# Will this change to a Trainium2 kernel pass its check?

The kernel runs 3 model parts in a row (unet, mamba780, pythia1b) on the 8 cores of one Trainium2 chip. It is written with Tile and Bass and kept as a source tree under src/, which a build step joins into one file. The check builds it, runs it in the instruction-level simulator with the race detector on, and compares the outputs with a reference. The source before the change passes.

## The change

~~~diff
--- a/src/mamba/gate.py
+++ b/src/mamba/gate.py
@@ -1,8 +1,12 @@
 from src.common.kernel import ACT, ALU, BF
 from src.mamba.config import MINE
-def silu(k, c, bank):
+def copy_z(k, c, bank):
     k.act.wait_ge(k.sem("mj.pe"), 9 - c)
-    k.act.activation(k.sb["sz"][:, c], bank[:, 0:MINE], ACT.Silu, scale=k.sb["rst"][:, c : c + 1]).then_inc(k.sem("mg.ac"), 1)
+    k.act.wait_ge(k.sem("mn.pool"), 1)
+    k.act.activation(k.sb["sz"][:, c], bank[:, 0:MINE], ACT.Identity, scale=k.sb["rst"][:, c : c + 1]).then_inc(k.sem("mg.z"), 1)
+def silu(k, c):
+    k.act.wait_ge(k.sem("mg.z"), 3 - c)
+    k.act.activation(k.sb["sz"][:, c], k.sb["sz"][:, c], ACT.Silu).then_inc(k.sem("mg.ac"), 1)
 def gate(k, c, bank):
     s, v, a = k.sb, k.dve, k.act
     v.wait_ge(k.sem("ms.pe"), 10 - 2 * c)
--- a/src/mamba/plan.py
+++ b/src/mamba/plan.py
@@ -25,8 +25,7 @@
     ("dx", (P, 18), F32), ("dl", (P, 18), F32), ("dt", (P, 18), F32), ("da", (P, 18), F32), ("na", (P, 6), F32), ("nrl", (P, 18), F32),
     ("tot", (P, 18), F32), ("er", (P, 18), F32), ("de", (P, 18), F32), ("et", (P, 18), F32), ("ssq", (P, 3), F32),
     ("ssg", (P, 8, 3), F32), ("rs", (P, 3), F32), ("rs24", (24, 1), F32), ("selx", (P, 4, OUT_B), F32)])
-EARLY = UNET_LOADS
-FIRST = EARLY + 1
+FIRST = UNET_LOADS
 L_Z, L_ZX, L_U, L_UX, L_BC, L_BCX, L_DT, L_DTX, L_O = range(FIRST, FIRST + 9)
 LOADS = FIRST + 9
 def _rows(dst, src):
--- a/src/pythia/plan.py
+++ b/src/pythia/plan.py
@@ -1,6 +1,7 @@
 from src.common.arena import pack
 from src.common.kernel import BF, F32, P
-from src.mamba.plan import EARLY, LOADS as MAMBA_LOADS
+from src.mamba.plan import LOADS as MAMBA_LOADS
+from src.unet.plan import EARLY
 from src.pythia.config import CHUNKS, HEAD, NROWS, OWN, TOK, UP
 PLAN = pack("PK", 0, [("kT", (P, 2, TOK, 128), BF), ("pwq", (P, CHUNKS, HEAD), BF), ("pwk", (P, CHUNKS, HEAD), BF), ("pwv", (P, CHUNKS, HEAD), BF),
                       ("vp", (P, TOK, HEAD), BF)])
@@ -17,7 +18,7 @@
 PLAN += pack("MA", 7680, [("rv", (P, 8, 2 * TOK), F32), ("y2row", (TOK, 2048), BF), ("po", (P, CHUNKS, TOK), F32), ("ysl", (P, 2, TOK), F32),
                           ("y2s", (TOK, HEAD), BF), ("lnst", (TOK, 24), F32), ("lnmv", (TOK, 2), F32), ("lnr", (TOK, 1), F32), ("smx", (TOK, 4), F32)])
 L_KP = EARLY
-L_Q, L_K, L_V, L_VP, L_UP0, L_UP1, L_PO, L_DN0, L_DN1 = range(MAMBA_LOADS, MAMBA_LOADS + 9)
+L_K, L_Q, L_V, L_VP, L_UP0, L_UP1, L_PO, L_DN0, L_DN1 = range(MAMBA_LOADS, MAMBA_LOADS + 9)
 def _thirds(dst, src, cuts):
     return [(dst[:, a:b], src[:, a:b]) for a, b in zip(cuts, cuts[1:])]
 def _rows(x):
--- a/src/schedule.py
+++ b/src/schedule.py
@@ -17,39 +17,41 @@
     load.vectors(k)
     k.act.wait_ge(arrival(k, 0, "B"), 16)
     prep.dmas(k)
-    p_prep.dmas(k)
     conv.convolve1(k)
     after_gather(k, 0)
-    stream.issue(k, unet.L_C2, weights[unet.L_C2 : unet.L_KS])
+    stream.issue(k, unet.L_C2, weights[unet.L_C2 : unet.EARLY])
+    stream.issue(k, pythia.L_KP, pythia.early(k))
     conv.block2(k)
     prep.columns(k, k.ps[7])
     prep.diagonals(k)
-    k.pe.wait_ge(k.sem("un.h"), 2)
-    p_prep.columns(k, k.ps[1])
     after_gather(k, 1)
-    stream.issue(k, unet.L_KS, weights[unet.L_KS :])
-    stream.issue(k, pythia.L_KP, pythia.early(k))
+    stream.issue(k, unet.L_KS, weights[unet.EARLY :])
+    inputs = mamba.loads(k)
+    stream.issue(k, mamba.L_Z, inputs[0:2])
     conv.convolve2(k)
     conv.block3(k)
-    k.pe.wait_ge(k.sem("pp.dv"), 1)
-    p_prep.keys(k, (k.ps[0], k.ps[1]))
-    k.pe.wait_ge(k.sem("pk.ac"), 6)
+    p_prep.dmas(k)
     after_gather(k, 2)
-    stream.issue(k, mamba.FIRST, mamba.loads(k))
+    stream.issue(k, mamba.L_U, inputs[2:])
     stream.issue(k, mamba.L_O, mamba.output_loads(k))
+    stream.issue(k, pythia.L_K, pythia.resident(k, "k"))
     attention.run(k)
     conv.send(k, 3, "gB", 256)
     prep.gains(k)
     prep.repeats(k)
+    k.pe.wait_ge(k.sem("un.h"), 8)
+    p_prep.columns(k, k.ps[5])
+    p_prep.keys(k, (k.ps[0], k.ps[1]))
     after_gather(k, 3)
     stream.issue(k, pythia.L_Q, pythia.resident(k, "q"))
     output.project(k)
 def mamba_layer(k, y0):
     b = k.ps
     after_gather(k, 4)
-    stream.issue(k, pythia.L_K, pythia.resident(k, "kvp"))
+    stream.issue(k, pythia.L_V, pythia.resident(k, "vp"))
     stream.issue(k, pythia.L_UP0, pythia.up(k, 0))
     stream.issue(k, pythia.L_UP1, pythia.up(k, 1))
+    k.pe.wait_ge(k.sem("pk.ac"), 6)
     output.turn_rows(k)
     norm.squares(k)
     proj.begin(k)
@@ -66,34 +68,43 @@
     decay.cumulate(k, b[0])
     for x in range(2):
         m_conv.scale(k, x)
-    for g, m in ((0, 1), (1, 2)):
-        decay.fades(k, g, (b[7], b[0])[g % 2])
+    for m in (1, 2):
         proj.channels(k, b[3 + m], 384 + 128 * m)
+    decay.fades(k, 0, b[7])
+    proj.gate(k, b[6], 2, "mn.dv", 2)
+    gate.copy_z(k, 2, b[6])
     for x in (3, 4):
         m_conv.scale(k, x)
-    for g, tiles in ((2, (0, 1)), (3, (2,)), (4, (3, 4))):
-        decay.fades(k, g, (b[7], b[0])[g % 2])
-        for x in tiles:
-            m_conv.taps(k, x)
+    decay.fades(k, 1, b[0])
+    m_conv.taps(k, 0)
+    m_conv.taps(k, 1)
+    proj.gate(k, b[6], 1, "mg.z", 1)
+    decay.fades(k, 2, b[7])
+    gate.copy_z(k, 1, b[6])
+    m_conv.taps(k, 2)
+    decay.fades(k, 3, b[0])
+    proj.gate(k, b[6], 0, "mg.z", 2)
+    gate.copy_z(k, 0, b[6])
+    decay.fades(k, 4, b[7])
+    m_conv.taps(k, 3)
+    m_conv.taps(k, 4)
     load_table(k, SILU)
     for x in range(5):
         m_conv.activate(k, x)
-    proj.gate(k, b[6], 2, "mn.dv", 2)
+    m_output.residual24(k, b[0])
+    k.pe.wait_ge(k.sem("mg.z"), 3)
+    m_output.residual(k, b[6])
+    k.sp.wait_ge(k.sem("mo.xp"), 1)
+    k.sp.wait_ge(k.sem("mj.pe"), 9)
+    weights = pythia.last(k)
+    stream.issue(k, pythia.L_PO, weights[0:2])
     ssd.link(k, b[7])
     ssd.turn(k)
-    proj.gate(k, b[1], 1, "mc.ac", 1)
-    m_output.residual24(k, b[0])
-    m_output.residual(k, b[3])
-    weights = pythia.last(k)
     ssd.values(k)
-    proj.gate(k, b[2], 0, "mc.ac", 2)
-    k.sp.wait_ge(k.sem("mo.xp"), 1)
-    k.sp.wait_ge(k.sem("mj.pe"), 9)
-    stream.issue(k, pythia.L_PO, weights[0:2])
-    gate.silu(k, 2, b[6])
+    gate.silu(k, 2)
     ssd.states(k, b[7], b[0])
-    for i, bank in ((1, b[1]), (0, b[2])):
-        gate.silu(k, i, bank)
+    for c in (1, 0):
+        gate.silu(k, c)
     ssd.inside(k, 2, b[4])
     ssd.carried(k, 2, b[7])
     gate.gate(k, 2, b[4])
@@ -102,23 +113,23 @@
     ssd.inside(k, 0, b[3])
     gate.turn(k, 2, b[6])
     ssd.carried_dve(k, 1, b[0])
+    on_rank0_wait(k, "un.rows", got)
     gate.send24(k)
     for c, bank, out in ((1, b[5], b[1]), (0, b[3], b[2])):
         gate.gate(k, c, bank)
         gate.turn(k, c, out)
     k.pe.wait_ge(k.sem("mg.out"), 1)
     m_output.last24(k, b[4])
+    p_prep.gains(k)
+    k.sp.wait_ge(k.sem("un.own"), 16)
     m_output.hand_over(k)
-    p_prep.gains(k)
-    k.pool.wait_ge(k.sem("mo.r"), 32)
-    gate.send(k)
-    k.sp.wait_ge(k.sem("mo.r"), 32)
-    stream.issue(k, pythia.L_DN1, weights[2:])
-    k.sp.wait_ge(k.sem("un.own"), 16)
-    on_rank0_wait(k, "un.rows", got)
 def pythia_layer(k, y1):
     b = k.ps
     load_table(k, EXP)
+    k.pool.wait_ge(k.sem("mo.r"), 32)
+    gate.send(k)
+    k.sp.wait_ge(k.sem("mg.r"), 32)
+    stream.issue(k, pythia.L_DN1, pythia.last(k)[2:])
     p_output.begin(k)
     p_norm.statistics(k)
     p_norm.turn(k, "xh", b[3], "pn.dv", 7)
--- a/src/unet/output.py
+++ b/src/unet/output.py
@@ -5,12 +5,17 @@
 from src.unet.plan import L_O
 def project(k):
     pe, v, s, o, y, g, vec = k.pe, k.dve, k.sb, k.sem("un.o"), k.sem("un.y"), k.sb["gB"], k.sb["vec"]
-    for piece, value in (("A", 32), ("F", 64), ("B", 32)):
-        pe.wait_ge(arrival(k, 3, piece), value)
+    def part(chunks, a, b, first, last):
+        for ch in chunks:
+            mm = pe.matmul(k.ps[2][:, a:b], s["wo"][:, ch, 0:128], g[:, ch, COL + a : COL + b], start=(first and ch == 0), stop=(last and ch == 7), skip_group_check=True)
+        return mm
     pe.wait_ge(ring(k, L_O), TURN * (L_O // RING + 1))
-    for ch in range(CHUNKS):
-        mm = pe.matmul(k.ps[2][:], s["wo"][:, ch, 0:128], g[:, ch, COL : COL + 512], start=(ch == 0), stop=(ch == 9))
-    mm.then_inc(o, 1)
+    pe.wait_ge(arrival(k, 3, "A"), 32)
+    part(range(8), 0, 256, True, False)
+    pe.wait_ge(arrival(k, 3, "F"), 64)
+    part((8, 9), 0, 512, False, False)
+    pe.wait_ge(arrival(k, 3, "B"), 32)
+    part(range(8), 256, 512, False, True).then_inc(o, 1)
     for ch in range(CHUNKS):
         for j in range(4):
             at = COL + 128 * j
--- a/src/unet/plan.py
+++ b/src/unet/plan.py
@@ -53,8 +53,8 @@
     ("ptc", (P, 4, 512), BF, "MA", 12288),
     ("yT", (P, CHUNKS, 384), BF, "YT", 0),
 ]
-L_C1, L_C2, L_Q, L_QS, L_K, L_KS, L_V, L_VS, L_O = 0, 3, 6, 7, 8, 9, 10, 11, 12
-LOADS = 13
+L_C1, L_C2, L_Q, L_QS, L_K, EARLY, L_KS, L_V, L_VS, L_O = 0, 3, 6, 7, 8, 9, 10, 11, 12, 13
+LOADS = 14
 def _rows(dst, src):
     by = src.rearrange("(r q) n -> r q n", q=160)
     return [(dst[:, 0:8], src.rearrange("(r q) n -> q r n", q=160)[0:128])] + [(dst[:, 8 + h], by[:, 128 + h : 160 : 2]) for h in range(2)]
@@ -71,6 +71,6 @@
     last = w["o"].rearrange("(k q) n -> k q n", q=320)[:, 128:192].rearrange("k (x h) n -> k x (h n)", h=2)
     wo = s["wo"]
     out.append([(wo[:, 0:8:2], by[0:128]), (wo[:, 1:8:2], by[192:320]), (wo[:, 8:10].rearrange("p h n -> p (h n)"), last)])
-    assert len(out) == LOADS
+    assert len(out) == LOADS - 1
     return out
 
~~~

## Review

The change itself moves weight loads, gate projections and early pythia preparation. This look asks in what order the old schedule in src/schedule.py issues loads and pythia preparation.

~~~text
$ cat -n src/schedule.py | sed -n '1,80p'
1	from src.common import arena, stream
2	from src.common.exchange import PIECES, arrival, on_rank0_wait, sends_done
3	from src.common.kernel import BF
4	from src.common.tables import EXP, GELU, SILU, load_table
5	from src.mamba import conv as m_conv, decay, gate, norm, output as m_output, plan as mamba, prep, proj, ssd
6	from src.pythia import attention as p_attention, ffn, norm as p_norm, output as p_output, plan as pythia, prep as p_prep, qkv as p_qkv
7	from src.unet import attention, conv, load, output, plan as unet
8	def after_gather(k, n):
9	    k.sp.wait_ge(arrival(k, n, "B"), 16 * (n // 2 + 1))
10	def unet_layer(k):
11	    load.dmas(k)
12	    weights = unet.loads(k)
13	    stream.issue(k, 0, weights[0 : unet.L_C2])
14	    load.turn(k)
15	    prep.columns_begin(k)
16	    conv.block1(k)
17	    load.vectors(k)
18	    k.act.wait_ge(arrival(k, 0, "B"), 16)
19	    prep.dmas(k)
20	    p_prep.dmas(k)
21	    conv.convolve1(k)
22	    after_gather(k, 0)
23	    stream.issue(k, unet.L_C2, weights[unet.L_C2 : unet.L_KS])
24	    conv.block2(k)
25	    prep.columns(k, k.ps[7])
26	    prep.diagonals(k)
27	    k.pe.wait_ge(k.sem("un.h"), 2)
28	    p_prep.columns(k, k.ps[1])
29	    after_gather(k, 1)
30	    stream.issue(k, unet.L_KS, weights[unet.L_KS :])
31	    stream.issue(k, pythia.L_KP, pythia.early(k))
32	    conv.convolve2(k)
33	    conv.block3(k)
34	    k.pe.wait_ge(k.sem("pp.dv"), 1)
35	    p_prep.keys(k, (k.ps[0], k.ps[1]))
36	    k.pe.wait_ge(k.sem("pk.ac"), 6)
37	    after_gather(k, 2)
38	    stream.issue(k, mamba.FIRST, mamba.loads(k))
39	    stream.issue(k, mamba.L_O, mamba.output_loads(k))
40	    attention.run(k)
41	    conv.send(k, 3, "gB", 256)
42	    prep.gains(k)
43	    prep.repeats(k)
44	    after_gather(k, 3)
45	    stream.issue(k, pythia.L_Q, pythia.resident(k, "q"))
46	    output.project(k)
47	def mamba_layer(k, y0):
48	    b = k.ps
49	    after_gather(k, 4)
50	    stream.issue(k, pythia.L_K, pythia.resident(k, "kvp"))
51	    stream.issue(k, pythia.L_UP0, pythia.up(k, 0))
52	    stream.issue(k, pythia.L_UP1, pythia.up(k, 1))
53	    output.turn_rows(k)
54	    norm.squares(k)
55	    proj.begin(k)
56	    got = output.send_rows(k, y0)
57	    proj.dt(k, b[0])
58	    proj.channels(k, b[3], 384)
59	    norm.sums(k, b[7])
60	    for x in range(2):
61	        proj.channels(k, b[1 + x], 768 + 128 * x)
62	    norm.spread(k, b[6])
63	    decay.steps(k, b[0])
64	    m_conv.pad(k)
65	    m_conv.scale(k, 2)
66	    decay.cumulate(k, b[0])
67	    for x in range(2):
68	        m_conv.scale(k, x)
69	    for g, m in ((0, 1), (1, 2)):
70	        decay.fades(k, g, (b[7], b[0])[g % 2])
71	        proj.channels(k, b[3 + m], 384 + 128 * m)
72	    for x in (3, 4):
73	        m_conv.scale(k, x)
74	    for g, tiles in ((2, (0, 1)), (3, (2,)), (4, (3, 4))):
75	        decay.fades(k, g, (b[7], b[0])[g % 2])
76	        for x in tiles:
77	            m_conv.taps(k, x)
78	    load_table(k, SILU)
79	    for x in range(5):
80	        m_conv.activate(k, x)
~~~

This look asks where src/mamba/plan.py puts the z weights and other inputs, since loads 14 and 15 now go out after the second gather instead of after the third.

~~~text
$ cat -n src/mamba/plan.py | sed -n '1,61p'
1	from concourse import bass
2	from src.common.arena import pack
3	from src.common.kernel import BF, F32, P
4	from src.mamba.config import BC, CHUNKS, DT, EXTRA, MINE, OUT, OUT_A, OUT_B, U, WIDTH, Z
5	from src.unet.plan import LOADS as UNET_LOADS
6	KC = CHUNKS + EXTRA
7	PLAN = pack("CONST", 4096, [("tri", (P, 128), F32), ("ones_f", (P, 128), F32), ("mask4", (P, 512), BF), ("mask_f", (P, 512), F32)])
8	PLAN += pack("MW", 0, [("win", (P, KC, WIDTH), BF)])
9	PLAN += pack("CONST", 1632, [("tri_bf", (P, 128), BF), ("dah", (P, 18), BF), ("dal", (P, 18), BF), ("gT24", (P, 3, 24), BF)])
10	PLAN += pack("MO", 0, [("wom", (P, 24, OUT), BF)])
11	PLAN += pack("UG", 0, [("G", (P, 24, 384), BF)])
12	PLAN += pack("UA", 6400, [
13	    ("E", (P, 18, 128), BF), ("vald", (P, 3, MINE), BF), ("vald2", (P, 2, MINE), BF), ("S1", (P, MINE), BF), ("S2", (P, MINE), BF),
14	    ("ysum", (P, 2, MINE), F32)])
15	PLAN += pack("UA", 19456, [("wcol", (P, 10), BF), ("sel", (P, 4, OUT_B), BF)])
16	PLAN += pack("UG", 18432, [
17	    ("link", (P, 384), BF), ("put2", (P, 2, 128), BF), ("y1a", (P, 3, OUT_A), BF), ("y1b", (P, 3, OUT_B), BF), ("xb", (P, 3, OUT_B), BF),
18	    ("G24", (P, 24, 24), BF), ("ssg24", (24, 8), F32), ("y24", (24, OUT), BF), ("x24", (24, OUT), BF)])
19	PLAN += pack("MA", 0, [("sq", (P, CHUNKS, 384), BF)])
20	PLAN += pack("MA", 0, [("sz", (P, 3, MINE), BF), ("mg", (P, 3, MINE), BF), ("gT", (P, 3, 384), BF), ("sqj", (P, MINE), BF)])
21	PLAN += pack("MA", 7680, [("Rb", (P, 384), F32), ("uS", (P, 5, 392), BF), ("valT", (P, 3, 384), BF), ("putT", (P, 384), BF), ("getT", (P, 384), BF)])
22	PLAN += pack("MA", 16992, [
23	    ("dg", (P, 20, 128), BF), ("dskip", (P, 3, 128), BF), ("mvrow", (17, 128), BF), ("trow", (4, 640), BF), ("brow3", (1, 18), BF),
24	    ("gcol", (P, 17), F32), ("tapc", (P, 20), F32), ("b18", (P, 18), F32), ("skc", (P, 3), F32), ("rst", (P, 3), F32),
25	    ("dx", (P, 18), F32), ("dl", (P, 18), F32), ("dt", (P, 18), F32), ("da", (P, 18), F32), ("na", (P, 6), F32), ("nrl", (P, 18), F32),
26	    ("tot", (P, 18), F32), ("er", (P, 18), F32), ("de", (P, 18), F32), ("et", (P, 18), F32), ("ssq", (P, 3), F32),
27	    ("ssg", (P, 8, 3), F32), ("rs", (P, 3), F32), ("rs24", (24, 1), F32), ("selx", (P, 4, OUT_B), F32)])
28	EARLY = UNET_LOADS
29	FIRST = EARLY + 1
30	L_Z, L_ZX, L_U, L_UX, L_BC, L_BCX, L_DT, L_DTX, L_O = range(FIRST, FIRST + 9)
31	LOADS = FIRST + 9
32	def _rows(dst, src):
33	    by = src.rearrange("(r q) n -> r q n", q=160)
34	    return [(dst[:, 0:8], src.rearrange("(r q) n -> q r n", q=160)[0:128])] + [(dst[:, 8 + h], by[:, 128 + h : 160 : 2]) for h in range(2)]
35	def _extra(dst, src):
36	    last = src[1408:1440].rearrange("(c h) n -> c h n", h=2)
37	    return [(dst[:, 10], src[1280:1408]), (dst[0:96, 11], src[1440:1536]), (dst[0:16, 12:14], last)]
38	def loads(k):
39	    win, w = k.sb["win"], {x: k.ins[f"mamba780_w_{x}"] for x in ("z", "u", "dt")}
40	    mine = w["u"][:, bass.ds(k.rank(k.sp) * MINE, MINE)]
41	    out = []
42	    for at, n, src in ((Z, MINE, w["z"]), (U, MINE, mine), (BC, 256, w["u"][:, 3072:3328]), (DT, 6, w["dt"])):
43	        out += [_rows(win[:, :, at : at + n], src[0:1280]), _extra(win[:, :, at : at + n], src)]
44	    return out
45	def output_loads(k):
46	    w, rank = k.sb["wom"], k.rank(k.sp)
47	    by = k.ins["mamba780_w_o"].rearrange("(k p) n -> p k n", p=128)
48	    a, b = by[:, :, bass.ds(rank * OUT_A, OUT_A)], by[:, :, bass.ds(rank * OUT_B + 1280, OUT_B)]
49	    return [[(w[:, 0:12, 0:OUT_A], a[:, 0:12]), (w[:, 12:24, 0:OUT_A], a[:, 12:24]), (w[:, :, OUT_A:OUT], b)]]
50	def vectors(k):
51	    s, ins = k.sb, {x: k.ins[f"mamba780_{x}"] for x in ("g_a", "taps", "dt_bias", "a_log", "skip", "g_o")}
52	    g, r = ins["g_a"], s["mvrow"]
53	    by = g[0:1280].rearrange("(r q) -> r q", q=160)
54	    out = [(r[0:8, :], by[:, 0:128], False)]
55	    out += [(r[8 + h : 9 + h, :].rearrange("o (r c) -> o r c", r=8), by[:, 128 + h : 160 : 2].unsqueeze(0), True) for h in range(2)]
56	    out += [(r[10:11, :], g[1280:1408].unsqueeze(0), False), (r[11:12, 0:96], g[1440:1536].unsqueeze(0), False)]
57	    out += [(r[12 + h : 13 + h, 0:16], g[1408 + h : 1440 : 2].unsqueeze(0), True) for h in range(2)]
58	    out += [(r[14:17, :], ins["g_o"].rearrange("(m p) -> m p", p=128), False)]
59	    mine = ins["taps"][:, bass.ds(k.rank(k.act) * MINE, MINE)]
60	    out += [(s["trow"][:, 0:384], mine, False), (s["trow"][:, 384:640], ins["taps"][:, 3072:3328], False)]
61	    return out + [(s["brow3"][:, 6 * i : 6 * i + 6], ins[x].unsqueeze(0), False) for i, x in enumerate(("dt_bias", "a_log", "skip"))]
~~~

The change moves residual24 and residual among the gate steps. This look asks which banks, waits and increments src/mamba/output.py uses there, for mo.xp and the new bank 6.

~~~text
$ cat -n src/mamba/output.py | sed -n '1,78p'
1	from src.common.exchange import to_rank0
2	from src.common.kernel import ALU, AXIS, BF
3	from src.common.stream import RING, TURN, ring
4	from src.mamba.config import EPS, INNER, OUT, OUT_A, OUT_B
5	from src.mamba.plan import L_O
6	PICK = (0, 1, 8, 9)
7	def residual(k, bank):
8	    s, pe = k.sb, k.pe
9	    for c in range(3):
10	        for i, ch in enumerate(PICK):
11	            mm = pe.matmul(bank[:, OUT_B * c : OUT_B * c + OUT_B], s["yT"][:, ch, 128 * c : 128 * c + 128], s["sel"][:, i], start=(i == 0), stop=(i == 3))
12	    mm.then_inc(k.sem("mo.xp"), 1)
13	    k.dve.wait_ge(k.sem("mo.xp"), 1)
14	    k.dve.tensor_copy(s["xb"][:].rearrange("p c n -> p (c n)"), bank[:, 0 : 3 * OUT_B]).then_inc(k.sem("mo.x"), 1)
15	def residual24(k, bank):
16	    s, pe, b, eye = k.sb, k.pe, bank[:].bitcast(BF), k.sb["eye_bf"]
17	    pe.transpose(b[0:24, 0:128], s["x0"][:, 360:384], eye[:])
18	    pe.transpose(b[0:24, 128:160], s["x1"][64:96, 104:128], eye[64:96, 64:96])
19	    for i, ch in enumerate(PICK):
20	        mm = pe.matmul(bank[0:24, 128 : 128 + OUT_B], s["yT"][:, ch, 360:384], s["sel"][:, i], start=(i == 0), stop=(i == 3))
21	    mm.then_inc(k.sem("mo.pe24"), 1)
22	    v = k.dve
23	    v.wait_ge(k.sem("mo.pe24"), 1)
24	    v.tensor_copy(s["x24"][:, 0:OUT_A], b[0:24, 0:OUT_A])
25	    v.tensor_copy(s["x24"][:, OUT_A:OUT], bank[0:24, 128 : 128 + OUT_B]).then_inc(k.sem("mo.dv24"), 1)
26	def scale(k, out, sums, dv, value, pool):
27	    v = k.dve
28	    v.tensor_reduce(out, sums, AXIS.X, ALU.add).then_inc(dv, 1)
29	    v.wait_ge(dv, value - 1)
30	    v.tensor_scalar(out, out, 1.0 / INNER, EPS, ALU.mult, ALU.add).then_inc(dv, 1)
31	    k.pool.wait_ge(dv, value)
32	    k.pool.tensor_tensor(out, out, k.sb["neghalf"][0 : out.shape[0], 0:1], ALU.pow).then_inc(pool, 1)
33	def last24(k, bank):
34	    s, pe, v = k.sb, k.pe, k.dve
35	    pe.wait_ge(ring(k, L_O), TURN * (L_O // RING + 1))
36	    pe.wait_ge(k.sem("mg.r24"), 32)
37	    for kk in range(24):
38	        mm = pe.matmul(bank[0:24, 0:OUT], s["G24"][:, kk], s["wom"][:, kk], start=(kk == 0), stop=(kk == 23))
39	    mm.then_inc(k.sem("mo.pe24"), 1)
40	    v.wait_ge(k.sem("mg.r24"), 32)
41	    scale(k, s["rs24"][:], s["ssg24"][:], k.sem("mo.dv24"), 3, k.sem("mo.pool24"))
42	    v.wait_ge(k.sem("mo.pool24"), 1)
43	    v.wait_ge(k.sem("mo.pe24"), 2)
44	    v.scalar_tensor_tensor(s["y24"][:], bank[0:24, 0:OUT], s["rs24"][:], s["x24"][:], ALU.mult, ALU.add).then_inc(k.sem("mo.dv24"), 1)
45	def hand_over(k):
46	    p, x, y = k.pool, k.sb["xrow"], k.sb["y24"]
47	    p.wait_ge(k.sem("mo.dv24"), 4)
48	    how = dict(remote_sem=k.sem("mo.r"), local_sem=k.sem("mg.l"), repeat="R p c -> S p (R c)")
49	    p.remote_dma_broadcast_einops(x[:, 0 : 8 * OUT_A], y[:, 0:OUT_A], **how)
50	    p.remote_dma_broadcast_einops(x[:, 8 * OUT_A :], y[:, OUT_A:OUT], **how)
51	def block_scale(k, c):
52	    k.dve.wait_ge(k.sem("mg.r"), 32)
53	    scale(k, k.sb["rs"][:, c : c + 1], k.sb["ssg"][:, :, c], k.sem("mo.dv"), 6 - 2 * c, k.sem("mo.pool"))
54	def project(k, c, bank):
55	    s, pe = k.sb, k.pe
56	    pe.wait_ge(k.sem("mg.r"), 32)
57	    for kk in range(24):
58	        mm = pe.matmul(bank[:, 0:OUT], s["G"][:, kk, 128 * c : 128 * c + 128], s["wom"][:, kk], start=(kk == 0), stop=(kk == 23))
59	    mm.then_inc(k.sem("mo.pe"), 1)
60	def evacuate(k, c, bank):
61	    s, v, n = k.sb, k.dve, 3 - c
62	    rs = s["rs"][:, c : c + 1]
63	    v.wait_ge(k.sem("mo.x"), 1)
64	    v.wait_ge(k.sem("mo.pool"), n)
65	    v.wait_ge(k.sem("mo.pe"), n)
66	    v.scalar_tensor_tensor(s["y1a"][:, c], bank[:, 0:OUT_A], rs, s["xt"][:, c], ALU.mult, ALU.add)
67	    v.scalar_tensor_tensor(s["y1b"][:, c], bank[:, OUT_A:OUT], rs, s["xb"][:, c], ALU.mult, ALU.add).then_inc(k.sem("mo.y"), 1)
68	def rows(k, dram):
69	    a, b = k.sb["y1a"][:], k.sb["y1b"][:]
70	    out = dram.rearrange("(i p) c -> p i c", p=128)
71	    first = 8 * OUT_A
72	    def moves(r):
73	        return [(out[:, :, OUT_A * r : OUT_A * r + OUT_A], a), (out[:, :, first + OUT_B * r : first + OUT_B * r + OUT_B], b)]
74	    k.pool.wait_ge(k.sem("mo.y"), 3)
75	    k.sp.wait_ge(k.sem("mo.y"), 3)
76	    for dst, src in moves(0):
77	        k.sp.dma_start(out=dst, in_=src).then_inc(k.sem("mo.own"), 16)
78	    return to_rank0(k, moves, "mo.rows")
~~~

The plan placed sz and sq both at MA 0. This look asks which engine writes and reads sq in src/mamba/norm.py, who writes rst, and who raises mn.pool and mn.dv.

~~~text
$ cat -n src/mamba/norm.py | sed -n '1,34p'
1	from src.common.exchange import arrival
2	from src.common.kernel import ACT, ALU
3	from src.mamba.config import CH, CHUNKS, EPS
4	GATHER = 4
5	SPLIT = (("mn.sqd", range(0, 6)), ("mn.sqa", range(6, 10)))
6	def squares(k):
7	    y, sq = k.sb["yT"], k.sb["sq"]
8	    for eng in (k.dve, k.act):
9	        for piece, value in (("A", 48), ("F", 96), ("B", 48)):
10	            eng.wait_ge(arrival(k, GATHER, piece), value)
11	    for ch in SPLIT[0][1]:
12	        k.dve.tensor_tensor(sq[:, ch], y[:, ch], y[:, ch], ALU.mult).then_inc(k.sem("mn.sqd"), 1)
13	    for ch in SPLIT[1][1]:
14	        k.act.activation(sq[:, ch], y[:, ch], ACT.Square).then_inc(k.sem("mn.sqa"), 1)
15	def sums(k, bank):
16	    s, pe, v, tp, dv = k.sb, k.pe, k.dve, k.sem("mn.pe"), k.sem("mn.dv")
17	    for name, chunks in SPLIT:
18	        pe.wait_ge(k.sem(name), len(chunks))
19	    for i in range(3):
20	        for ch in range(CHUNKS):
21	            mm = pe.matmul(bank[:, i : i + 1], s["sq"][:, ch, 128 * i : 128 * i + 128], s["wcol"][:, ch : ch + 1], start=(ch == 0), stop=(ch == 9))
22	    mm.then_inc(tp, 1)
23	    v.wait_ge(tp, 1)
24	    v.tensor_scalar(s["rst"][:], bank[:, 0:3], 1.0 / CH, EPS, ALU.mult, ALU.add).then_inc(dv, 1)
25	    k.pool.wait_ge(dv, 1)
26	    k.pool.tensor_tensor(s["rst"][:], s["rst"][:], s["neghalf"][:, 0:3], ALU.pow).then_inc(k.sem("mn.pool"), 1)
27	def spread(k, bank):
28	    s, pe, tp = k.sb, k.pe, k.sem("mn.pe")
29	    pe.wait_ge(k.sem("mn.pool"), 1)
30	    for i in range(3):
31	        mm = pe.matmul(bank[:, 128 * i : 128 * i + 128], s["rst"][:, i : i + 1].to_broadcast([128, 128]), s["eye"][:])
32	    mm.then_inc(tp, 1)
33	    k.dve.wait_ge(tp, 2)
34	    k.dve.tensor_copy(s["Rb"][:], bank[:, 0:384]).then_inc(k.sem("mn.dv"), 1)
~~~

The gate projections are moved ahead and share bank 6. This look asks how src/mamba/proj.py counts mj.pe and what proj.gate does with its semaphore name and value.

~~~text
$ cat -n src/mamba/proj.py | sed -n '1,23p'
1	from src.common.exchange import arrival
2	from src.mamba.config import CHUNKS, DT, MINE, WIDTH, Z
3	from src.mamba.norm import GATHER
4	def begin(k):
5	    for piece, value in (("A", 48), ("F", 96), ("B", 48)):
6	        k.pe.wait_ge(arrival(k, GATHER, piece), value)
7	    k.pe.wait_ge(k.sem("mp.w"), 14)
8	    k.pe.wait_ge(k.sem("un.y"), 4)
9	def dt(k, bank):
10	    s, pe = k.sb, k.pe
11	    for i in range(3):
12	        for ch in range(CHUNKS):
13	            mm = pe.matmul(bank[:, 6 * i : 6 * i + 6], s["yT"][:, ch, 128 * i : 128 * i + 128], s["win"][:, ch, DT:WIDTH], start=(ch == 0), stop=(ch == 9))
14	    mm.then_inc(k.sem("mj.pe"), 1)
15	def channels(k, bank, first):
16	    for ch in range(CHUNKS):
17	        mm = k.pe.matmul(bank[:, 0:384], k.sb["win"][:, ch, first : first + 128], k.sb["yT"][:, ch], start=(ch == 0), stop=(ch == 9))
18	    mm.then_inc(k.sem("mj.pe"), 1)
19	def gate(k, bank, i, sem, value):
20	    k.pe.wait_ge(k.sem(sem), value)
21	    for ch in range(CHUNKS):
22	        mm = k.pe.matmul(bank[:, 0:384], k.sb["yT"][:, ch, 128 * i : 128 * i + 128], k.sb["win"][:, ch, Z : Z + MINE], start=(ch == 0), stop=(ch == 9))
23	    mm.then_inc(k.sem("mj.pe"), 1)
~~~

The fades are interleaved with the gate copies on the scalar engine. This look asks how src/mamba/decay.py waits between engines and which banks and semaphores the fades use.

~~~text
$ cat -n src/mamba/decay.py | sed -n '1,59p'
1	from src.common.kernel import ACT, ALU
2	def blocks(ap):
3	    return ap.rearrange("p (c h) -> p c h", c=3)
4	def steps(k, bank):
5	    s, v, a, dv, ac = k.sb, k.dve, k.act, k.sem("md.dv"), k.sem("md.ac")
6	    a.wait_ge(k.sem("mp.dv"), 5)
7	    a.activation(s["na"][:], s["b18"][:, 6:12], ACT.Exp).then_inc(ac, 1)
8	    v.wait_ge(k.sem("mj.pe"), 1)
9	    v.wait_ge(k.sem("mn.pool"), 1)
10	    v.tensor_tensor(blocks(s["dx"][:]), blocks(bank[:, 0:18]), s["rst"][:].unsqueeze(2).to_broadcast([128, 3, 6]), ALU.mult).then_inc(dv, 1)
11	    v.wait_ge(dv, 1)
12	    v.tensor_tensor(blocks(s["dx"][:]), blocks(s["dx"][:]), s["b18"][:, 0:6].unsqueeze(1).to_broadcast([128, 3, 6]), ALU.add).then_inc(dv, 1)
13	    a.wait_ge(dv, 2)
14	    a.activation(s["dl"][:], s["dx"][:], ACT.Abs).then_inc(ac, 1)
15	    a.wait_ge(ac, 2)
16	    a.activation(s["dl"][:], s["dl"][:], ACT.Exp, scale=-1.0).then_inc(ac, 1)
17	    a.wait_ge(ac, 3)
18	    a.activation(s["dl"][:], s["dl"][:], ACT.Ln, bias=1.0).then_inc(ac, 1)
19	    v.wait_ge(ac, 4)
20	    v.scalar_tensor_tensor(s["dt"][:], s["dx"][:], 0.0, s["dl"][:], ALU.max, ALU.add).then_inc(dv, 1)
21	    v.wait_ge(dv, 3)
22	    na = s["na"][:].unsqueeze(1).to_broadcast([128, 3, 6])
23	    v.scalar_tensor_tensor(blocks(s["da"][:]), blocks(s["dt"][:]), -1.0, na, ALU.mult, ALU.mult).then_inc(dv, 1)
24	    v.wait_ge(dv, 4)
25	    v.tensor_copy(s["dah"][:], s["da"][:]).then_inc(dv, 1)
26	    v.wait_ge(dv, 5)
27	    v.tensor_tensor(s["dal"][:], s["da"][:], s["dah"][:], ALU.subtract).then_inc(dv, 1)
28	def cumulate(k, bank):
29	    s, pe, v, a, dv, ac = k.sb, k.pe, k.dve, k.act, k.sem("md.dv"), k.sem("md.ac")
30	    pe.wait_ge(dv, 4)
31	    pe.matmul(bank[:, 0:18], s["tri"][:], s["da"][:])
32	    pe.matmul(bank[:, 18:36], s["ones_f"][:], s["da"][:]).then_inc(k.sem("md.pe"), 1)
33	    v.wait_ge(k.sem("md.pe"), 1)
34	    v.tensor_scalar(s["nrl"][:], bank[:, 0:18], -1.0, None, ALU.mult).then_inc(dv, 1)
35	    v.tensor_copy(s["tot"][:], bank[:, 18:36]).then_inc(dv, 1)
36	    v.wait_ge(dv, 8)
37	    v.tensor_tensor(s["de"][:], s["tot"][:], s["nrl"][:], ALU.add).then_inc(dv, 1)
38	    a.wait_ge(dv, 9)
39	    a.activation(s["er"][:], s["nrl"][:], ACT.Exp, scale=-1.0).then_inc(ac, 1)
40	    a.activation(s["de"][:], s["de"][:], ACT.Exp).then_inc(ac, 1)
41	    a.activation(s["et"][:], s["tot"][:], ACT.Exp).then_inc(ac, 1)
42	def fades(k, g, bank):
43	    s, pe, a, fp, fa = k.sb, k.pe, k.act, k.sem("mf.pe"), k.sem("mf.ac")
44	    n = 4 if g < 4 else 2
45	    if g == 0:
46	        pe.wait_ge(k.sem("md.dv"), 9)
47	    elif g >= 2:
48	        pe.wait_ge(fa, 4 * (g - 1))
49	    pe.matmul(bank[:, 0 : 128 * n], s["eye_bf"][:], s["mask4"][:, 0 : 128 * n], start=True, stop=False)
50	    for i in range(n):
51	        q = 4 * g + i
52	        for term in ("dah", "dal"):
53	            mm = pe.matmul(bank[:, 128 * i : 128 * i + 128], s[term][:, q : q + 1].to_broadcast([128, 128]), s["tri_bf"][:], start=False,
54	                           stop=(i == n - 1 and term == "dal"))
55	    mm.then_inc(fp, 1)
56	    a.wait_ge(fp, g + 1)
57	    for i in range(n):
58	        q = 4 * g + i
59	        a.activation(s["E"][:, q], bank[:, 128 * i : 128 * i + 128], ACT.Exp, bias=s["nrl"][:, q : q + 1]).then_inc(fa, 1)
~~~

The residuals now come before link and turn. This look asks what banks and waits src/mamba/ssd.py uses in link, turn, values, states, inside and carried.

~~~text
$ cat -n src/mamba/ssd.py | sed -n '1,77p'
1	from src.common.kernel import ALU, BF
2	from src.mamba.config import HEAD, HEADS, MINE
3	def heads(ap):
4	    return ap.rearrange("p (h e) -> p h e", h=HEADS)
5	def over(col, c, n):
6	    return col[:, HEADS * c : HEADS * c + HEADS].unsqueeze(2).to_broadcast([128, HEADS, n])
7	def link(k, bank):
8	    s, pe, a, v = k.sb, k.pe, k.act, k.dve
9	    pe.wait_ge(k.sem("mc.ac"), 2)
10	    for c in range(3):
11	        t = slice(128 * c, 128 * c + 128)
12	        mm = pe.matmul(bank[:, t], s["putT"][:, t], s["getT"][:, t])
13	    mm.then_inc(k.sem("ms.pe"), 1)
14	    a.wait_ge(k.sem("ms.pe"), 1)
15	    a.copy(s["link"][:], bank[:, 0:384]).then_inc(k.sem("ms.ac"), 1)
16	    v.wait_ge(k.sem("ms.ac"), 1)
17	    for c in range(3):
18	        v.wait_ge(k.sem("mf.ac"), 6 * c + 6)
19	        e = s["E"][:, 6 * c : 6 * c + 6]
20	        v.tensor_tensor(e, e, s["link"][:, 128 * c : 128 * c + 128].unsqueeze(1).to_broadcast([128, HEADS, 128]), ALU.mult).then_inc(k.sem("ms.dv"), 1)
21	def turn(k):
22	    s, pe, sp = k.sb, k.pe, k.sem("ms.pe")
23	    b4, b5, eye = k.ps[4][:].bitcast(BF), k.ps[5][:].bitcast(BF), s["eye_bf"]
24	    pe.wait_ge(k.sem("mc.ac"), 5)
25	    for c in range(3):
26	        for m in range(3):
27	            dst = (b4[:, 512 * c : 512 * c + 384] if c < 2 else b5[:, 0:384])[:, 128 * m : 128 * m + 128]
28	            mm = pe.transpose(dst, s["valT"][:, m, 128 * c : 128 * c + 128], eye[:])
29	        if c == 1:
30	            mm.then_inc(sp, 1)
31	    for c in range(2):
32	        mm = pe.transpose(b5[:, 512 + 128 * c : 640 + 128 * c], s["putT"][:, 128 * c : 128 * c + 128], eye[:])
33	    mm.then_inc(sp, 1)
34	def values(k):
35	    s, v, a, sp, dv = k.sb, k.dve, k.act, k.sem("ms.pe"), k.sem("ms.dv")
36	    b4, b5 = k.ps[4][:].bitcast(BF), k.ps[5][:].bitcast(BF)
37	    a.wait_ge(sp, 3)
38	    a.copy(s["put2"][:].rearrange("p c n -> p (c n)"), b5[:, 512:768]).then_inc(k.sem("ms.ac"), 1)
39	    v.wait_ge(sp, 2)
40	    for c in range(2):
41	        v.tensor_tensor(heads(s["vald"][:, c]), heads(b4[:, 512 * c : 512 * c + 384]), over(s["dt"], c, HEAD), ALU.mult).then_inc(dv, 1)
42	    v.wait_ge(k.sem("md.ac"), 7)
43	    for c in range(2):
44	        v.wait_ge(dv, 4 + c)
45	        v.tensor_tensor(heads(s["vald2"][:, c]), heads(s["vald"][:, c]), over(s["de"], c, HEAD), ALU.mult).then_inc(dv, 1)
46	    v.wait_ge(k.sem("ms.ac"), 2)
47	    v.tensor_tensor(heads(s["vald"][:, 2]), heads(b5[:, 0:384]), over(s["dt"], 2, HEAD), ALU.mult).then_inc(dv, 1)
48	def states(k, bank1, bank2):
49	    s, pe, v, sp, dv = k.sb, k.pe, k.dve, k.sem("ms.pe"), k.sem("ms.dv")
50	    pe.wait_ge(dv, 7)
51	    pe.wait_ge(k.sem("ms.ac"), 2)
52	    for c, bank in enumerate((bank1, bank2)):
53	        pe.matmul(bank[:, 0:MINE], s["put2"][:, c], s["vald2"][:, c]).then_inc(sp, 1)
54	    v.wait_ge(sp, 4)
55	    v.tensor_copy(s["S1"][:], bank1[:, 0:MINE]).then_inc(dv, 1)
56	    v.tensor_tensor(heads(s["Rb"][:]), heads(bank1[:, 0:MINE]), over(s["et"], 1, HEAD), ALU.mult).then_inc(dv, 1)
57	    v.wait_ge(sp, 5)
58	    v.wait_ge(dv, 10)
59	    v.tensor_tensor(s["S2"][:], s["Rb"][:], bank2[:, 0:MINE], ALU.add).then_inc(dv, 1)
60	def inside(k, c, bank):
61	    s, pe = k.sb, k.pe
62	    pe.wait_ge(k.sem("ms.dv"), 8)
63	    for m in range(3):
64	        pe.matmul(bank[:, 128 * m : 128 * m + 128], s["valT"][:, m, 128 * c : 128 * c + 128], s["dskip"][:, m], start=(m == 0), stop=False, skip_group_check=True)
65	    for h in range(HEADS):
66	        mm = pe.matmul(bank[:, HEAD * h : HEAD * h + HEAD], s["E"][:, 6 * c + h], s["vald"][:, c, HEAD * h : HEAD * h + HEAD],
67	                       start=False, stop=(h == HEADS - 1), skip_group_check=True)
68	    mm.then_inc(k.sem("ms.pe"), 1)
69	def carried_pe(k, c, bank):
70	    k.pe.wait_ge(k.sem("ms.dv"), 11)
71	    k.pe.matmul(bank[:, 0:MINE], k.sb["getT"][:, 128 * c : 128 * c + 128], k.sb["S2" if c == 2 else "S1"][:]).then_inc(k.sem("ms.pe"), 1)
72	def carried_dve(k, c, bank):
73	    k.dve.wait_ge(k.sem("ms.pe"), 11 - 2 * c)
74	    k.dve.tensor_tensor(heads(k.sb["ysum"][:, c - 1]), heads(bank[:, 0:MINE]), over(k.sb["er"], c, HEAD), ALU.mult).then_inc(k.sem("ms.dv"), 1)
75	def carried(k, c, bank):
76	    carried_pe(k, c, bank)
77	    carried_dve(k, c, bank)
~~~

The convolution taps are interleaved with fades and gate copies. This look asks on which engines src/mamba/conv.py works and what mc.ac counts, since two gate projections waited on it.

~~~text
$ cat -n src/mamba/conv.py | sed -n '1,23p'
1	from src.common.kernel import ACT, ALU
2	TAPS = (3, 4, 0, 1, 2)
3	LEFT = 8
4	PLACE = (1, 2, 0, 3, 4)
5	def pad(k):
6	    k.dve.memset(k.sb["uS"][:, :, 0:LEFT], 0.0).then_inc(k.sem("mc.dv"), 1)
7	def scale(k, x):
8	    v = k.dve
9	    v.wait_ge(k.sem("mn.dv"), 2)
10	    v.wait_ge(k.sem("mj.pe"), 2 + PLACE[x])
11	    v.tensor_tensor(k.sb["uS"][:, x, LEFT : LEFT + 384], k.ps[1 + x][:, 0:384], k.sb["Rb"][:], ALU.mult).then_inc(k.sem("mc.dv"), 1)
12	def taps(k, x):
13	    pe, s = k.pe, k.sb
14	    pe.wait_ge(k.sem("mc.dv"), 2 + PLACE[x])
15	    for j in range(4):
16	        at = LEFT - 3 + j
17	        mm = pe.matmul(k.ps[1 + x][:, 0:384], s["dg"][:, 4 * TAPS[x] + j], s["uS"][:, x, at : at + 384], start=(j == 0), stop=(j == 3))
18	    mm.then_inc(k.sem("mc.pe"), 1)
19	def activate(k, x):
20	    a, s = k.act, k.sb
21	    out = s["putT"][:] if x == 0 else s["getT"][:] if x == 1 else s["valT"][:, x - 2]
22	    a.wait_ge(k.sem("mc.pe"), 1 + x)
23	    a.activation(out, k.ps[1 + x][:, 0:384], ACT.Silu).then_inc(k.sem("mc.ac"), 1)
~~~

ssd.turn's wait for mc.ac 5 stood before residual24 on bank 0; in the change residual24 comes first, after fades(4), which waits mf.ac 12, while fades(3) fills bank 0 up to mf.ac 16. This look asks whether src/common/kernel.py adds automatic ordering.

~~~text
$ cat -n src/common/kernel.py | sed -n '1,27p'
1	from concourse import mybir
2	BF, F32 = mybir.dt.bfloat16, mybir.dt.float32
3	ACT = mybir.ActivationFunctionType
4	ALU = mybir.AluOpType
5	AXIS = mybir.AxisListType
6	P = 128
7	CORES = 8
8	class Placed(dict):
9	    touched = frozenset()
10	    def __getitem__(self, name):
11	        self.touched = self.touched | {name}
12	        return super().__getitem__(name)
13	class Kernel:
14	    def __init__(self, tc, ins, outs):
15	        nc = tc.nc
16	        self.tc, self.nc = tc, nc
17	        self.ins, self.outs = {n: x[:] for n, x in ins.items()}, [x[:] for x in outs]
18	        self.pe, self.act, self.dve, self.pool, self.sp = nc.tensor, nc.scalar, nc.vector, nc.gpsimd, nc.sync
19	        self.sb, self.ps, self.sems, self._rank = Placed(), Placed(), {}, {}
20	    def sem(self, name):
21	        if name not in self.sems:
22	            self.sems[name] = self.tc.alloc_semaphore(name.replace(".", "_"))
23	        return self.sems[name]
24	    def rank(self, eng):
25	        if id(eng) not in self._rank:
26	            self._rank[id(eng)] = eng.partition_id()
27	        return self._rank[id(eng)]
~~~

kernel.py uses raw engines and semaphores. This look asks where lib/concourse describes the race detector, so that it can be seen whether it judges by order of events or by observed times.

~~~text
$ grep -rnE 'race.?detect|vector.?clock|happens.?before' lib/concourse
(library or docs, not printed)
~~~

The grep in lib/concourse pointed to race_detector.pyi line 2 as the stub of the detector. This look asks whether it judges accesses by semaphore order or by simulated times, which decides whether the unguarded bank 0 access is reported.

~~~text
$ cat -n lib/concourse/race_detector.pyi | sed -n '1,70p'
(library or docs, not printed)
~~~

race_detector.pyi lines 44 to 49 describe PsumBankConflict, which covers unordered accesses of two engines to the same 32-partition quadrant of one PSUM bank, reads included. Does the check report bank 0, where residual24 writes while fades(3) may still be read?

## Verdict

1. The change moves loads and gate projections forward, and puts residual24 before ssd.link.
2. sz over sq, both at MA 0: copy_z waits for mn.pool 1, behind norm.sums; closed.
3. Bank 6: mn.dv 2, then mg.z 1, 2, 3; closed.
4. Bank 0: fades(3) fills it and ACT reads it with four Exp, bringing mf.ac from 12 to 16.
5. Before, link waited for mc.ac 2 and turn for mc.ac 5, which follow those reads on ACT, ahead of residual24.
6. Now the PE waits after fades(3) are mg.z 2 (copy_z(1), ahead of fades(3) on ACT), mf.ac 12, and mc.dv 5 and 6 from DVE. The wait for mg.z 3 comes after residual24. Nothing orders its transposes behind ACT's reads.
7. Likely a bank conflict report.

Forecast: data race.

## The check

~~~text
tile_stack_unet_mamba780_pythia1b.py: 34 modules, 1696 lines
E   concourse.bass_interp.WorkerRaceCondition: Worker process crashed during simulation: 1 (exit code 1), 2 (exit code 1), 3 (exit code 1), 4 (exit code 1), 5 (exit code 1), 6 (exit code 1), 7 (exit code 1), 8 (exit code 1)
E   Worker 1 raised bass_rust.PsumBankConflict: PSUM bank conflict (core 0): PE WRITE(bank0) and the earlier Activation READ(bank0) both use PSUM bank 0, partitions 0-31, and nothing orders them: the earlier instruction is Activation instruction #113 and engine PE is only synchronized with Activation instructions through #109. Two engines may not access one 2048-byte PSUM bank within the same 32-partition quadrant at the same time, reads included and whether or not their bytes overlap (here partitions 0-127 on Activation and 0-23 on PE): the bank is one single-ported RAM per partition and the hardware does not arbitrate. On trn2 the NEFF runs to completion and NRT reports TRAINIUM_NC_ERROR_TYPE_PSUM_COLLISION (NRT_EXEC_COMPLETED_WITH_ERR, code 1004), a colliding read can return corrupted data and a colliding Activation or DVE write is mostly dropped; measured for every pairing of a PE write, an Activation read or write and a DVE read or write in one block, clean across quadrants and across banks. Order the two with a semaphore wait, or put them on different banks. (neuron-cc's schedu
E   Prior Instruction I-2134 : ACT Activation out=[dt.bfloat16@timed_kernel/E_155_set+1920:[[2304, 128], [1, 128]]] in=[dt.float32@bank0_set+384:[[512, 128], [1, 128]], dt.float32@timed_kernel/nrl_197_set+15:[[18, 128], [1, 1]], 1, 0] func=ActivationFunctionType.Exp  update:S[mf_ac]++1 layer=timed_kernel
E   Current Instruction I-2179 :  PE Matmult out=[dt.bfloat16@bank0_set:[[1024, 24], [1, 128]]] in=[dt.bfloat16@timed_kernel/eye_bf_97_set:[[128, 128], [1, 128]], dt.bfloat16@timed_kernel/x0_108_set+360:[[512, 128], [1, 24]]] start_tensor_calc=True stop_tensor_calc=True is_transpose=True tile_size=(128, 32) tile_position=(0, 0)  layer=timed_kernel
E   Prior READ AP: PhysicalAccessPattern(ap=[[512, 128], [1, 128]], offset=384, dtype=dt.float32, dynamic_ap_info=None, memref='bank0', memsetref='bank0_set', shape_register=None, bass_ap=None)
E   Current WRITE AP: PhysicalAccessPattern(ap=[[1024, 24], [1, 128]], offset=0, dtype=dt.bfloat16, dynamic_ap_info=None, memref='bank0', memsetref='bank0_set', shape_register=None, bass_ap=None)
E   Prior Instruction Traceback:
E     File "test_sim_stack_unet_mamba780_pythia1b.py", line 1161, in test_tile_stack_unet_mamba780_pythia1b
E       _rtest()
E     File "test_sim_stack_unet_mamba780_pythia1b.py", line 867, in test_tile_stack_unet_mamba780_pythia1b
E       _ret = tile_stack_unet_mamba780_pythia1b_kernel(tc, ins, outs)
E     File "src/main.py:9, in tile_stack_unet_mamba780_pythia1b_kernel
E       schedule__run(common_kernel__Kernel(tc, ins, outs))
E     File "src/schedule.py:178, in schedule__run
E       schedule__mamba_layer(k, y0)
E     File "src/schedule.py:85, in schedule__mamba_layer
E       mamba_decay__fades(k, 3, b[0])
E     File "src/mamba/decay.py:59, in mamba_decay__fades
E       a.activation(s["E"][:, q], bank[:, 128 * i : 128 * i + 128], common_kernel__ACT.Exp, bias=s["nrl"][:, q : q + 1]).then_inc(fa, 1)
E   Current Instruction Traceback:
E     File "test_sim_stack_unet_mamba780_pythia1b.py", line 1161, in test_tile_stack_unet_mamba780_pythia1b
E       _rtest()
E     File "test_sim_stack_unet_mamba780_pythia1b.py", line 867, in test_tile_stack_unet_mamba780_pythia1b
E       _ret = tile_stack_unet_mamba780_pythia1b_kernel(tc, ins, outs)
E     File "src/main.py:9, in tile_stack_unet_mamba780_pythia1b_kernel
E       schedule__run(common_kernel__Kernel(tc, ins, outs))
E     File "src/schedule.py:178, in schedule__run
E       schedule__mamba_layer(k, y0)
E     File "src/schedule.py:94, in schedule__mamba_layer
E       mamba_output__residual24(k, b[0])
E     File "src/mamba/output.py:17, in mamba_output__residual24
E       pe.transpose(b[0:24, 0:128], s["x0"][:, 360:384], eye[:])
E   (The other workers' errors are in this exception's `raised`, and on stderr.)
1 failed
~~~

## Finding the cause

The check did report bank 0: the PE transpose of residual24 against the last Exp of fades(3), with PE synchronized only through Activation instruction 109 of 113. copy_z(0) follows fades(3) on ACT and raises mg.z to 3. Does waiting for mg.z 3 before residual24 let the kernel pass?

The message names a PE write to bank 0 from residual24 (src/mamba/output.py line 17) and an earlier Activation read of bank 0 by an Exp of fades(3) (src/mamba/decay.py line 59), with nothing ordering them. The four Exp instructions bring mf.ac from 12 to 16. After fades(3) the PE waits for mg.z 2, raised by copy_z(1) ahead of these Exps, for mf.ac 12 in fades(4), and for mc.dv from DVE. Before the change ssd.turn waited for mc.ac 5 ahead of residual24. The change moved residual24 in front of ssd.link and ssd.turn and placed the wait for mg.z 3 after it. copy_z(0), which raises mg.z to 3, follows the Exps on ACT.

~~~diff
--- a/src/schedule.py
+++ b/src/schedule.py
@@ -91,8 +91,8 @@
     load_table(k, SILU)
     for x in range(5):
         m_conv.activate(k, x)
+    k.pe.wait_ge(k.sem("mg.z"), 3)
     m_output.residual24(k, b[0])
-    k.pe.wait_ge(k.sem("mg.z"), 3)
     m_output.residual(k, b[6])
     k.sp.wait_ge(k.sem("mo.xp"), 1)
     k.sp.wait_ge(k.sem("mj.pe"), 9)
~~~

The bank 0 conflict likely disappears, because mg.z 3 comes from copy_z(0), which ACT runs after the four Exps of fades(3). No cycle is expected: copy_z(0) waits for mj.pe 9, raised by the PE before this wait. The kernel likely passes, unless another hazard was hidden behind this stop.

~~~text
tile_stack_unet_mamba780_pythia1b.py: 34 modules, 1696 lines
Relative error of output 0 in the simulator: 2.764e-03
Relative error of output 1 in the simulator: 4.613e-03
Relative error of output 2 in the simulator: 5.408e-03
1 passed
~~~

The fix was run again with one part left out at a time (lines of the changed kernel):
- src/schedule.py:94: needed; without it: E   concourse.bass_interp.WorkerRaceCondition: Worker process crashed during simulation: 1 (exit code 1), 2 (exit code 1), 3 (exit code 1), 4 (exit code 1), 5 (exit code 1), 6 (exit code 1), 7 (exit c
- src/schedule.py:95: not needed, the check passes without it.

What is left of the fix, which passes:

~~~diff
--- a/src/schedule.py
+++ b/src/schedule.py
@@ -91,6 +91,7 @@
     load_table(k, SILU)
     for x in range(5):
         m_conv.activate(k, x)
+    k.pe.wait_ge(k.sem("mg.z"), 3)
     m_output.residual24(k, b[0])
     k.pe.wait_ge(k.sem("mg.z"), 3)
     m_output.residual(k, b[6])
~~~

## Why

In src/schedule.py the change put m_output.residual24 ahead of ssd.link and ssd.turn. The PE transposes of residual24 write bank 0, which the four Exp activations of fades(3) read on ACT, raising mf.ac from 12 to 16. Between fades(3) and residual24 the PE waited for mg.z 2, mf.ac 12, and mc.dv 5 and 6, none of which follows those Exps. The check raised PsumBankConflict on bank 0. With the PE's wait for mg.z 3 ahead of residual24 the kernel passed; without that line it crashed again, in a message cut off before its cause.

In these runs residual24's write to bank 0 held when the PE had first waited for a count that ACT raises after fades(3)'s Exps (mc.ac 5 in the source, mg.z 3 in the passing version), and failed when no such wait preceded it.

Read before the verdict: src/schedule.py:1-80, src/mamba/plan.py:1-61, src/mamba/output.py:1-78, src/mamba/norm.py:1-34, src/mamba/proj.py:1-23, src/mamba/decay.py:1-59, src/mamba/ssd.py:1-77, src/mamba/conv.py:1-23, src/common/kernel.py:1-27, lib/concourse/race_detector.pyi:1-70.
